# Will this change to a Trainium2 kernel pass its check?

The kernel runs 3 model parts in a row (vith, minicpm2, bitnet) on the 8 cores of one Trainium2 chip. It is written with Tile and Bass and kept as a source tree under src/, which a build step joins into one file. The check builds it, runs it in the instruction-level simulator with the race detector on, and compares the outputs with a reference. The source before the change passes.

## The change

~~~diff
--- a/src/bitnet/config.py
+++ b/src/bitnet/config.py
@@ -4,14 +4,14 @@
 HEADS = KV * GROUP
 QC, KC = D // 8, KV * E // 8
 QKV = QC + 2 * KC
+HALF, COLS = 64, (128, 128, 64)
 HIDDEN, HC, TILES = 3456, 432, 4
 PAIRS = MINE * KV
 SCALE = 0.088388348
-X1 = 1536
+X1, AGAIN = 1536, 1024
 SHARDS = {
     **{f"bitnet_w_{n}": (None, EIGHT) for n in ("q", "k", "v", "o", "gate", "up", "down")},
     "bitnet_k_past": (EIGHT, None, None, None), "bitnet_v_past": (EIGHT, None, None, None),
 }
-PACKED = [("bitnet_g_a", D), ("bitnet_g_m", D)]
-COLUMNS = [("bitnet_cos", 64, 64), ("bitnet_sin", 64, 64)]
+COLUMNS = [("bitnet_cos", 64, 64), ("bitnet_sin", 64, 64), ("bitnet_g_a", D, 128)]
 
--- a/src/bitnet/mlp.py
+++ b/src/bitnet/mlp.py
@@ -5,26 +5,31 @@
 from src.common.weave_cost import SOON, pe
 def up(k):
     k.stream.need("b.wg", "b.wu")
-    nc, hT = k.nc, k.kept["b.h2T"]
+    nc, (main, halves) = k.nc, k.kept["b.h2g"]
+    tiles = [main[:, r, BATCH * m : BATCH * m + BATCH] for r in range(8) for m in range(2)] + [halves[:, BATCH * (2 * i + 1) : BATCH * (2 * i + 2)] for i in range(4)]
     gate, upper = k.bank(FAST, [128, TILES, BATCH]), k.bank(FAST, [128, TILES, BATCH])
+    t, hidT = k.sbuf("b.gated", [128, TILES, BATCH], F32), k.sbuf("b.hidT", [128, TILES, BATCH])
+    parts = ((slice(0, 128), slice(0, TILES - 1)), (slice(0, HC % 128), slice(TILES - 1, TILES)))
     for ps, w in ((gate, k.kept["b.wg"]), (upper, k.kept["b.wu"])):
         for m in range(TILES):
             lo, hi = 128 * m, min(HC, 128 * m + 128)
             for f in range(KT):
-                nc.tensor.matmul(ps[: hi - lo, m, :], w[:, f, lo:hi], hT[:, f, :], start=f == 0, stop=f == KT - 1)
+                nc.tensor.matmul(ps[: hi - lo, m, :], w[:, f, lo:hi], tiles[f], start=f == 0, stop=f == KT - 1)
+        if ps is gate:
+            for part in parts:
+                r = k.kept["b.r2"][part[0], :].unsqueeze(1).to_broadcast([part[0].stop, part[1].stop - part[1].start, BATCH])
+                nc.vector.scalar_tensor_tensor(out=t[part], in0=gate[part], scalar=0.0, in1=r, op0=ALU.max, op1=ALU.mult)
+                nc.scalar.activation(out=t[part], in_=t[part], func=ACT.Square)
+                nc.vector.tensor_tensor(out=t[part], in0=t[part], in1=r, op=ALU.mult)
         yield pe(TILES * KT, BATCH)
-    r, t, hidT = k.sbuf("b.relu", [128, TILES, BATCH], F32), k.sbuf("b.gated", [128, TILES, BATCH], F32), k.sbuf("b.hidT", [128, TILES, BATCH])
-    for rows, tiles in ((slice(0, 128), slice(0, TILES - 1)), (slice(0, HC % 128), slice(TILES - 1, TILES))):
-        part = rows, tiles
-        nc.scalar.activation(out=r[part], in_=gate[part], func=ACT.Relu)
-        nc.vector.tensor_tensor(out=t[part], in0=r[part], in1=upper[part], op=ALU.mult)
-        nc.vector.tensor_tensor(out=hidT[part], in0=t[part], in1=r[part], op=ALU.mult)
+    for part in parts:
+        nc.vector.tensor_tensor(out=hidT[part], in0=t[part], in1=upper[part], op=ALU.mult)
     [hidg] = k.traffic.receive("f", [[128, 8, TILES * BATCH]])
     k.kept["b.hidg"] = hidg
     x, full = k.traffic.piece([hidg[:, :, : (TILES - 1) * BATCH], hidg[: HC % 128, :, (TILES - 1) * BATCH :]]), (TILES - 1) * BATCH
     x.gather(hidg[:, :, :full], hidT[:, : TILES - 1, :].rearrange("p m t -> p (m t)"), "R p c -> S p R c")
     x.gather(hidg[: HC % 128, :, full:], hidT[: HC % 128, TILES - 1, :], "R p c -> S p R c")
-    x.arrive(first=True)
+    x.arrive()
 def down(k):
     k.stream.need("b.wd")
     nc, hidg, w = k.nc, k.kept["b.hidg"], k.kept["b.wd"]
--- a/src/bitnet/norm.py
+++ b/src/bitnet/norm.py
@@ -1,26 +1,63 @@
 import concourse.bass as bass
 from src.bitnet import rows
-from src.bitnet.config import BATCH, D, KT, QC, X1
-from src.common import down, owner
-from src.common.group import FAST
+from src.bitnet.config import AGAIN, BATCH, COLS, D, HALF, KT, QC, X1
+from src.common import down, owner, transpose
+from src.common.group import FAST, place
+from src.common.kit import ALU, F32
 from src.common.weave import Wait
-from src.common.weave_cost import LANDED
+from src.common.weave_cost import LANDED, pe
 from src.minicpm2.config import CFG as MINICPM
+OWN = X1 // 128
+def _tile(x, f):
+    e, c = divmod(128 * f, X1 // 8)
+    n = min(128, X1 // 8 - c)
+    at = [X1 // 8 * place(e) + c] + [X1 // 8 * place(e + 1)] * (n < 128)
+    return [x[:, a : a + n] for a in at]
 def run(k):
-    nc, got, x = k.nc, k.traffic.slots["x"], k.sbuf("b.x", [128, D])
+    got = k.traffic.slots["x"]
     yield from down.sum_shares(k, MINICPM, FAST, k.kept["m.x1f"])
     k.traffic.receive("f", [])
     e = k.traffic.piece([got[:, :X1]])
     owner.gather_rows(e, got[:, :X1], k.kept["m.yf"][:, 0, :])
     e.arrive()
     yield Wait(LANDED)
+    x, gain = got[:BATCH, :X1], k.cols["bitnet_g_a"]
+    hT = k.kept["b.h1T"] = k.sbuf("b.h1T", [128, KT, BATCH])
+    rows.turn(k, [_tile(x, f) for f in range(8)], gain, hT, [(0, "dve"), (OWN, "dve")])
+    yield pe(8, BATCH)
+    rows.turn(k, [_tile(x, f) for f in range(8, OWN)], gain, hT, [(8, "act")])
+    yield pe(4, BATCH)
+def root(k):
+    x = k.traffic.slots["x"][:BATCH, :X1]
+    by, e = x.rearrange("t (j l c) -> t j l c", j=4, l=2), X1 // 8
+    rest = AGAIN - 5 * e
+    twice = [(by[:, :, 0, :], 2.0), (x[:, e : 2 * e], 2.0), (x[:, 3 * e : 3 * e + rest], 1.0)]
+    k.kept["b.r1"] = rows.root(k, ("b.ss", "b.j"), [by[:, 1:, 1, :]], twice)
+    yield 0.0
+def residual(k):
+    nc, x, got = k.nc, k.sbuf("b.x", [128, D]), k.traffic.slots["x"]
     to, from_ = owner.eighths(x[:BATCH, :X1], False), owner.eighths(got[:BATCH, :X1], True)
     nc.vector.tensor_copy(out=to[:, :, 0, :], in_=from_[:, :, 0, :])
     nc.scalar.copy(out=to[:, :, 1, :], in_=from_[:, :, 1, :])
-    nc.vector.tensor_copy(out=x[:BATCH, X1:], in_=x[:BATCH, : D - X1])
-    hT = k.kept["b.h1T"] = k.sbuf("b.h1T", [128, KT, BATCH])
-    yield from rows.turned_norm(k, ("b.ss", "b.hn"), x[:BATCH, :], k.packed["bitnet_g_a"], hT)
-    xres = k.kept["b.xres"] = k.sbuf("b.xres", [128, QC])
+    nc.vector.tensor_copy(out=x[:BATCH, X1:], in_=x[:BATCH, :AGAIN])
+    xres = k.sbuf("b.xres", [128, QC])
     pid = nc.scalar.partition_id()
     nc.scalar.dma_start(out=xres[:BATCH, :], in_=x[:BATCH, bass.ds(pid * QC, QC)])
+    yield 0.0
+    xT, xg, gain = k.sbuf("b.xT", [128, len(COLS), BATCH]), k.sbuf("b.xg", [128, len(COLS), BATCH]), k.kept["b.gain"]
+    ps = transpose.blocks(k, FAST, [xres[:BATCH, 128 * c : 128 * c + n] for c, n in enumerate(COLS)], rows=BATCH)
+    for c, n in enumerate(COLS):
+        nc.vector.tensor_copy(out=xT[:n, c, :], in_=ps[:n, c, :])
+        nc.vector.tensor_scalar(out=xg[:n, c, :], in0=ps[:n, c, :], scalar1=gain[:n, c : c + 1], scalar2=None, op0=ALU.mult)
+    k.kept.update({"b.xT": xT, "b.xg": xg})
+    yield 0.0
+def load_gain(k):
+    nc = k.nc
+    raw, out = k.sbuf("c.gain16", [128, len(COLS)]), k.sbuf("c.gain", [128, len(COLS)], F32)
+    mine = k.ins["bitnet_g_m"][:].rearrange("(r f) -> r f", r=8)[bass.ds(nc.gpsimd.partition_id(), 1), :].squeeze(0)
+    nc.gpsimd.memset(raw[:], 0.0)
+    nc.gpsimd.dma_start(out=raw[:, 0:2], in_=mine[: 2 * 128].rearrange("(m p) -> p m", p=128))
+    nc.gpsimd.dma_start(out=raw[:HALF, 2:3], in_=mine[2 * 128 :].rearrange("(m p) -> p m", p=HALF))
+    nc.gpsimd.tensor_copy(out=out[:], in_=raw[:])
+    k.kept["b.gain"] = out
 
--- a/src/bitnet/oproj.py
+++ b/src/bitnet/oproj.py
@@ -1,31 +1,51 @@
-from src.bitnet import rows
-from src.bitnet.config import BATCH, HEADS, KT, QC
+from src.bitnet.config import BATCH, COLS, D, HALF, HEADS, KT, QC
+from src.common import norms
 from src.common.group import FAST
-from src.common.kit import ALU, F32
+from src.common.kit import ACT, ALU, F32
 from src.common.weave import Wait
 from src.common.weave_cost import SOON, pe
 def run(k):
     k.stream.need("b.wo")
-    nc, w = k.nc, k.kept["b.wo"]
+    nc, w, gain = k.nc, k.kept["b.wo"], k.kept["b.gain"]
+    xT, xg = k.kept["b.xT"], k.kept["b.xg"]
     yield Wait(SOON)
-    mixo, half = k.sbuf("b.mixo", [128, HEADS, BATCH]), HEADS // 2
-    src = k.kept["b.mixg"][:].rearrange("p r (h j) -> p r h j", h=HEADS)
-    dst = mixo[:].rearrange("p h (r j) -> p r h j", r=8)
-    nc.vector.tensor_copy(out=dst[:, :, :half, :], in_=src[:, :, :half, :])
-    nc.scalar.copy(out=dst[:, :, half:, :], in_=src[:, :, half:, :])
-    ps = k.bank(FAST, [128, QC])
-    for f in range(KT):
-        nc.tensor.matmul(ps[:BATCH, :], mixo[:, f, :], w[:, f, :], start=f == 0, stop=f == KT - 1)
-    yield pe(KT, QC)
-    x1 = k.kept["b.x1"] = k.sbuf("b.x1", [128, QC], F32)
-    nc.vector.tensor_tensor(out=x1[:BATCH, :], in0=ps[:BATCH, :], in1=k.kept["b.xres"][:BATCH, :], op=ALU.add)
-    x1h = k.sbuf("b.x1h", [128, QC])
-    nc.scalar.copy(out=x1h[:BATCH, :], in_=x1[:BATCH, :])
-    [xg] = k.traffic.receive("f", [[128, 8, QC]])
-    e = k.traffic.piece([xg])
-    e.gather(xg[:BATCH, :, :], x1h[:BATCH, :], "R t c -> S t R c")
+    mix = k.kept["b.mixg"][:].rearrange("p r (h j) -> p r h j", h=HEADS)
+    ps, h = k.bank(FAST, [128, len(COLS), BATCH]), k.sbuf("b.h2", [128, len(COLS), BATCH])
+    main, halves = k.traffic.receive("f", [[128, 8, 2 * BATCH], [128, 9 * BATCH]])
+    k.kept["b.h2g"] = main, halves
+    e = k.traffic.piece([main, halves])
+    for c, n in enumerate(COLS):
+        for f in range(KT):
+            nc.tensor.matmul(ps[:n, c, :], w[:, f, 128 * c : 128 * c + n], mix[:, :, f, :], start=f == 0, stop=f == KT - 1)
+        nc.vector.scalar_tensor_tensor(out=h[:n, c, :], in0=ps[:n, c, :], scalar=gain[:n, c : c + 1], in1=xg[:n, c, :], op0=ALU.mult, op1=ALU.add)
+        if c == 1:
+            e.gather(main[:], h[:, :2, :].rearrange("p m t -> p (m t)"), "R p c -> S p R c")
+    by = lambda half: halves[HALF * half : HALF * half + HALF, BATCH * (1 - half) : BATCH * (9 - half)].rearrange("p (r t) -> p r t", r=8)
+    for half in range(2):
+        e.gather(by(half), h[:HALF, 2, :], "R p c -> S p R c")
     e.arrive()
-    yield Wait(SOON)
-    hT = k.kept["b.h2T"] = k.sbuf("b.h2T", [128, KT, BATCH])
-    yield from rows.turned_norm(k, ("b.ss2", "b.hm"), xg[:BATCH, :, :].rearrange("t r c -> t (r c)"), k.packed["bitnet_g_m"], hT)
+    yield pe(3 * KT, BATCH)
+    x1T, sq = k.sbuf("b.x1T", [128, len(COLS), BATCH], F32), k.sbuf("b.sq", [128, len(COLS), BATCH], F32)
+    for part in ((slice(0, 128), slice(0, 2)), (slice(0, HALF), slice(2, 3))):
+        nc.vector.tensor_tensor(out=x1T[part], in0=ps[part], in1=xT[part], op=ALU.add)
+        nc.scalar.activation(out=sq[part], in_=x1T[part], func=ACT.Square)
+    total, mine = k.bank(FAST, [1, BATCH]), k.sbuf("b.ss2", [1, BATCH], F32)
+    for c, n in enumerate(COLS):
+        nc.tensor.matmul(total[:], k.ones32[:n, 0:1], sq[:n, c, :], start=c == 0, stop=c == len(COLS) - 1)
+    nc.scalar.copy(out=mine[:1, :], in_=total[:])
+    got = k.traffic.sums
+    e = k.traffic.piece([got[:8, :BATCH]])
+    e.gather(got[:8, :BATCH], mine[:1, :], "R p c -> S (R p) c")
+    e.arrive()
+    ps, x1 = k.bank(FAST, [128, QC]), k.sbuf("b.x1", [128, QC], F32)
+    for c, n in enumerate(COLS):
+        nc.tensor.transpose(ps[:BATCH, 128 * c : 128 * c + n], x1T[:n, c, :], k.ident32[:n, :n])
+    nc.scalar.copy(out=x1[:BATCH, :], in_=ps[:BATCH, :])
+    k.kept["b.x1"] = x1
+def root(k):
+    ps, r = k.bank(FAST, [128, BATCH]), k.sbuf("b.r2", [128, BATCH], F32)
+    k.nc.tensor.matmul(ps[:], k.ones32[:8, :], k.traffic.sums[:8, :BATCH], start=True, stop=True)
+    norms.rstd(k, r[:], ps[:], scale=1.0 / D)
+    k.kept["b.r2"] = r
+    yield 0.0
 
--- a/src/bitnet/plan.py
+++ b/src/bitnet/plan.py
@@ -4,15 +4,14 @@
 REGIONS = [
     ("b.kn", PAIRS * 256, ("b.keys",)), ("b.kT", PAIRS * 256, attn), ("b.v", PAIRS * 256, attn), ("b.turn", 256, attn),
     *[(f"b.w{n}", KT * c * 2, qkv) for n, c in (("q", QC), ("kv", 2 * KC))], ("b.wo", KT * QC * 2, oproj), ("b.wg", KT * HC * 2, up), ("b.wu", KT * HC * 2, up), ("b.wd", 32 * QC * 2, down),
-    ("b.x", D * 2, norm), ("b.ss", 32, norm), ("b.hn", D * 2, norm), ("b.h1T", KT * BATCH * 2, qkv),
+    ("b.x", D * 2, ("b.res",)), ("b.ss", 32, qkv), ("b.ja", D, ("b.root",)), ("b.jd", D, ("b.root",)), ("b.h1T", KT * BATCH * 2, qkv),
     ("b.qkv", QKV * 2, attn),
     ("b.raw", 30 * MINE * 2, attn), ("b.q", NQ * 2, attn), ("b.kr", KV * MINE * 4, attn), ("b.prod", NQ * 2, attn), ("b.s", NQ * 4, attn),
     ("b.sm", 32, attn), *[(f"b.p{a}", 129 * 2, attn) for a in range(2)], *[(f"b.d{a}", 256, attn) for a in range(2)],
     ("b.pT", NQ * 2, attn), ("b.pv", NQ * 4, attn), ("b.mixT", NQ * 2, oproj),
-    ("b.mixo", HEADS * BATCH * 2, oproj),
-    ("b.xres", QC * 2, oproj), ("b.x1", QC * 4, down), ("b.x1h", QC * 2, oproj),
-    ("b.ss2", 32, oproj), ("b.hm", D * 2, oproj), ("b.h2T", KT * BATCH * 2, up),
-    ("b.relu", 4 * BATCH * 4, up), ("b.gated", 4 * BATCH * 4, up), ("b.hidT", 4 * BATCH * 2, down),
+    ("b.xres", QC * 2, ("b.res",)), ("b.xT", 3 * BATCH * 2, oproj), ("b.xg", 3 * BATCH * 2, oproj), ("b.h2", 3 * BATCH * 2, up), ("b.x1T", 3 * BATCH * 4, oproj),
+    ("b.sq", 3 * BATCH * 4, oproj), ("b.ss2", BATCH * 4, up), ("b.x1", QC * 4, down), ("b.r2", BATCH * 4, up),
+    ("b.gated", 4 * BATCH * 4, up), ("b.hidT", 4 * BATCH * 2, down),
     ("b.y", QC * 2, ("end",)),
 ]
 
--- a/src/bitnet/qkv.py
+++ b/src/bitnet/qkv.py
@@ -1,5 +1,6 @@
 from src.bitnet.config import BATCH, D, KC, KT, MINE, QC, QKV
 from src.common.group import FAST
+from src.common.kit import ACT, ALU
 from src.common.weave_cost import pe
 def run(k):
     k.stream.need("b.wq", "b.wkv")
@@ -14,7 +15,9 @@
             nc.tensor.matmul(to, hT[:, f, :], w[:, f, :], start=f == 0, stop=f == KT - 1)
         at += w.shape[2]
     yield pe(KT, QKV)
-    nc.vector.tensor_copy(out=qkv[:BATCH, :], in_=ps[:BATCH, :])
+    r = k.kept["b.r1"]
+    nc.vector.tensor_scalar(out=qkv[:BATCH, :QC], in0=ps[:BATCH, :QC], scalar1=r, scalar2=None, op0=ALU.mult)
+    nc.scalar.activation(out=qkv[:BATCH, QC:], in_=ps[:BATCH, QC:], func=ACT.Copy, scale=r)
     x, at = k.traffic.piece(got), 0
     for t, n in zip(got, (QC, KC, KC)):
         x.scatter(t[:MINE, :].rearrange("j (r f) -> j r f", r=8), qkv[:BATCH, at : at + n], "R (S j) f -> S j R f")
--- a/src/bitnet/rows.py
+++ b/src/bitnet/rows.py
@@ -1,30 +1,37 @@
-from src.bitnet.config import BATCH, D, KT
-from src.common import norms, transpose
+from src.bitnet.config import BATCH, D
+from src.common import norms
 from src.common.group import FAST
-from src.common.kit import ACT, ALU, F32
-from src.common.weave import Wait
-from src.common.weave_cost import pe
-HALF = D // 2
-def turned_norm(k, names, x, gain, dst):
-    nc = k.nc
-    ss, hn = names
-    t, h = k.sbuf(ss, [128, 4], F32), k.sbuf(hn, [128, D])
-    lo, hi = slice(0, HALF), slice(HALF, D)
-    norms.square_sum(k, t[:BATCH, 0:1], x[:, lo], h[:BATCH, lo])
-    nc.vector.tensor_tensor_reduce(out=h[:BATCH, hi], in0=x[:, hi], in1=x[:, hi], scale=1.0, scalar=0.0, op0=ALU.mult, op1=ALU.add, accum_out=t[:BATCH, 1:2])
-    nc.vector.tensor_tensor(out=t[:BATCH, 2:3], in0=t[:BATCH, 0:1], in1=t[:BATCH, 1:2], op=ALU.add)
-    r = t[:BATCH, 3:4]
-    norms.rstd(k, r, t[:BATCH, 2:3], scale=1.0 / D)
-    nc.vector.tensor_scalar(out=h[:BATCH, lo], in0=x[:, lo], scalar1=r, scalar2=None, op0=ALU.mult)
-    nc.scalar.activation(out=h[:BATCH, hi], in_=x[:, hi], func=ACT.Copy, scale=r)
-    yield Wait(1.5)
-    for first, n in ((0, 8), (8, 4), (12, 8)):
-        ps = transpose.blocks(k, FAST, [h[:BATCH, f : D : KT] for f in range(first, first + n)], rows=BATCH)
-        if n == 4:
-            for f in range(first, first + n):
-                nc.scalar.activation(out=dst[:, f, :], in_=ps[:, f - first, :], func=ACT.Copy, scale=gain[:, f : f + 1])
+from src.common.kit import ACT, ALU, BF16, F32
+def turn(k, parts, gain, dst, places):
+    nc, n = k.nc, len(parts)
+    ps = k.bank(FAST, [128, n, BATCH], BF16)
+    for j, runs in enumerate(parts):
+        for i, run in enumerate(runs):
+            m = run.shape[1]
+            nc.tensor.transpose(ps[m * i : m * i + m, j, :], run, k.ident[:BATCH, :BATCH])
+    for at, engine in places:
+        if engine == "act":
+            for j in range(n):
+                nc.scalar.activation(out=dst[:, at + j, :], in_=ps[:, j, :], func=ACT.Copy, scale=gain[:, at + j : at + j + 1])
         else:
-            by = gain[:, first : first + n].unsqueeze(2).to_broadcast([128, n, BATCH])
-            nc.vector.tensor_tensor(out=dst[:, first : first + n, :], in0=ps[:], in1=by, op=ALU.mult)
-        yield pe(n, BATCH)
+            by = gain[:, at : at + n].unsqueeze(2).to_broadcast([128, n, BATCH])
+            nc.vector.tensor_tensor(out=dst[:, at : at + n, :], in0=ps[:], in1=by, op=ALU.mult)
+def root(k, names, on_act, on_dve):
+    nc, (s, junk) = k.nc, names
+    n = len(on_act) + len(on_dve)
+    t = k.sbuf(s, [128, n + 2], F32)
+    size = lambda part: part.shape[1:] if len(part.shape) > 2 else (1, part.shape[1])
+    for j, part in enumerate(on_act):
+        a, b = size(part)
+        to = k.sbuf(f"{junk}a", [128, D // 2])[:BATCH, : a * b]
+        norms.square_sum(k, t[:BATCH, j : j + 1], part, to.rearrange("t (a b) -> t a b", a=a) if len(part.shape) > 2 else to)
+    for j, (part, factor) in enumerate(on_dve, len(on_act)):
+        a, b = size(part)
+        to = k.sbuf(f"{junk}d", [128, D // 2])[:BATCH, : a * b]
+        to = to.rearrange("t (a b) -> t a b", a=a) if len(part.shape) > 2 else to
+        nc.vector.tensor_tensor_reduce(out=to, in0=part, in1=part, scale=factor, scalar=0.0, op0=ALU.mult, op1=ALU.add, accum_out=t[:BATCH, j : j + 1])
+    total, r = t[:BATCH, n : n + 1], t[:BATCH, n + 1 : n + 2]
+    nc.vector.tensor_reduce(out=total, in_=t[:BATCH, :n], axis=norms.AXIS.X, op=ALU.add)
+    norms.rstd(k, r, total, scale=1.0 / D)
+    return r
 
--- a/src/bitnet/weights.py
+++ b/src/bitnet/weights.py
@@ -1,8 +1,8 @@
 from src.common.stream import Load
 KEYS = [Load("b.kn", "keys", "bitnet_k_past", beside=("b.kT",))]
 LOADS = [
-    Load("b.wq", "packed", "bitnet_w_q"), Load("b.wkv", "packed", "bitnet_w_k", "bitnet_w_v"),
+    Load("b.wq", "natural", "bitnet_w_q"), Load("b.wkv", "natural", "bitnet_w_k", "bitnet_w_v"),
     Load("b.v", "values", "bitnet_v_past"), Load("b.wo", "natural", "bitnet_w_o"),
-    Load("b.wg", "packed", "bitnet_w_gate"), Load("b.wu", "packed", "bitnet_w_up"), Load("b.wd", "by_core", "bitnet_w_down"),
+    Load("b.wg", "paired", "bitnet_w_gate"), Load("b.wu", "paired", "bitnet_w_up"), Load("b.wd", "by_core", "bitnet_w_down"),
 ]
 
--- a/src/common/consts.py
+++ b/src/common/consts.py
@@ -22,6 +22,8 @@
     nc = k.nc
     k.ident32 = k.sbuf("c.ident32", [128, 128], F32)
     nc.vector.tensor_copy(out=k.ident32[:], in_=k.ident[:])
+    k.ones32 = k.sbuf("c.ones32", [128, 128], F32)
+    nc.vector.memset(k.ones32[:], 1.0)
     k.swap = k.sbuf("c.swap", [128, 128])
     for j in range(4):
         nc.vector.tensor_copy(out=k.swap[:, 32 * j : 32 * j + 32], in_=k.ident[:, 32 * (j ^ 1) : 32 * (j ^ 1) + 32])
--- a/src/common/exchange.py
+++ b/src/common/exchange.py
@@ -1,18 +1,21 @@
 from contextlib import contextmanager
+from src.common.kit import F32
 CHIP = [list(range(8))]
 PIECES, SENDS = 38, 28
 HELD_BACK = 9
 SLOTS = {"f": (7680, 6144), "m": (6144, 6144), "l": (3072, 3072)}
 HELD = {"x": 3072}
+SUMS = 384
 WHOLE = {"v": (512, 1280), "m": (512, 1536)}
 _BYTES = {**{f"{c}{n}": size for c, sizes in SLOTS.items() for n, size in enumerate(sizes)}, **HELD}
-REGIONS = [(f"x.{name}", size, ("end",)) for name, size in _BYTES.items()]
+REGIONS = [*[(f"x.{name}", size, ("end",)) for name, size in _BYTES.items()], ("x.sums", SUMS, ("end",))]
 class Traffic:
     def __init__(self, k):
         self.k, self.taken, self.open, self.turn = k, 0, [], dict.fromkeys(SLOTS, 1)
         self.slots = {name: k.sbuf(f"x.{name}", [128, size // 2]) for name, size in _BYTES.items()}
         self.whole = {name: k.nc.dram_tensor(f"{name}_whole", list(shape), k.bf16, addr_space="Shared") for name, shape in WHOLE.items()}
-        self.outs = [*(t[:] for t in self.slots.values()), *(t[:, :] for t in self.whole.values())]
+        self.sums = k.sbuf("x.sums", [128, SUMS // 4], F32)
+        self.outs = [*(t[:] for t in self.slots.values()), self.sums[:], *(t[:, :] for t in self.whole.values())]
     def receive(self, chain, shapes):
         self.turn[chain] = turn = 1 - self.turn[chain]
         views, at = [], 0
--- a/src/common/norms.py
+++ b/src/common/norms.py
@@ -1,4 +1,4 @@
-from src.common.kit import ACT, ALU, EXP, F32
+from src.common.kit import ACT, ALU, AXIS, EXP, F32
 def rstd(k, out, var, scale=1.0):
     k.tables(EXP)
     k.nc.scalar.activation(out=out, in_=var, func=ACT.Ln, scale=scale, bias=k.eps[: out.shape[0], :])
--- a/src/common/stream.py
+++ b/src/common/stream.py
@@ -39,13 +39,28 @@
             parts.append((t[:, at : at + full, :], src[: 128 * full, :].rearrange("(m p) c -> p m c", p=128)))
             parts.append((t[:rest, at + full : at + full + 1, :], src[128 * full :, :].unsqueeze(1)))
         return t, parts
+    def paired(self, region, name):
+        w = self.k.ins[name]
+        part = w.shape[0] // 8
+        t = self._tile(region, [128, w.shape[0] // 128, w.shape[1]])
+        parts = [(t[:, 2 * r : 2 * r + 2, :], w[part * r : part * r + 256, :].rearrange("(m p) c -> p m c", p=128)) for r in range(8)]
+        for half in range(2):
+            src = w[:, :].rearrange("(i r f) c -> r f i c", r=2, f=part)[half, 256:, :, :]
+            parts.append((t[64 * half : 64 * half + 64, 16:, :], src))
+        return t, parts
     def keys(self, region, name):
         rows = self.k.ins[name][:, :, :, :].rearrange("j h s e -> (j h s) e")
         return self._whole(region, rows.rearrange("(m p r) e -> p m (r e)", p=128, r=2))
     def values(self, region, name):
         return self._whole(region, self.k.ins[name][:, :, :, :].rearrange("j h s e -> s (j h) e"))
-    def natural(self, region, name, rows=128):
-        return self._whole(region, self.k.ins[name][:, :].rearrange("(t p) c -> p t c", p=rows))
+    def natural(self, region, *names, rows=128):
+        from_, at, parts = [self.k.ins[n] for n in names], 0, []
+        t = self._tile(region, [128, from_[0].shape[0] // rows, sum(w.shape[1] for w in from_)])
+        for w in from_:
+            n = w.shape[1]
+            parts += self._by_tiles(t[:rows, :, at : at + n], w[:, :].rearrange("(t p) c -> p t c", p=rows))
+            at += n
+        return t, parts
     def packed(self, region, *names):
         from_, at, parts = [self.k.ins[n] for n in names], 0, []
         t = self._tile(region, [128, from_[0].shape[0] // 128, sum(w.shape[1] for w in from_)])
--- a/src/schedule.py
+++ b/src/schedule.py
@@ -30,12 +30,11 @@
 SHARDS = {**v_config.SHARDS, **m_config.SHARDS, **b_config.SHARDS}
 COLUMNS = [*v_config.COLUMNS, *b_config.COLUMNS]
 OWN_ROWS = [*v_config.OWN_ROWS, *m_config.OWN_ROWS]
-PACKED = b_config.PACKED
 OWN_BYTES = 2 * sum(n // 8 for _, n in OWN_ROWS)
 ALWAYS = [("c.ident", 256), ("c.ident32", 512), ("c.ones", 256), ("c.cols", 512), ("c.eps", 32), ("c.masks", 512), ("c.swap", 256),
-          ("c.unit", 512), ("c.own", OWN_BYTES), ("c.widen", 10 * 256), ("c.packed", 4 * sum(n // 128 for _, n in PACKED))]
+          ("c.unit", 512), ("c.own", OWN_BYTES), ("c.widen", 10 * 256), ("c.ones32", 512), ("c.gain", 16)]
 LONG = ["b.turn", "m.turn", "m.q", "m.k", "m.v", *[f"v.{n}{g.tag}" for g in GROUPS for n in ("mz", "xres")], "v.qk", "v.v"]
-FIRST = [("c.cols16", 256), ("c.eighths", OWN_BYTES), ("c.spread", 256), ("c.packed16", 2 * sum(n // 128 for _, n in PACKED))]
+FIRST = [("c.cols16", 256), ("c.eighths", OWN_BYTES), ("c.spread", 256), ("c.gain16", 8)]
 REGIONS = [*[(n, b, ("end",)) for n, b in ALWAYS], *[(n, b, ("prepare",)) for n, b in FIRST], *v_plan.REGIONS, *m_plan.REGIONS, *b_plan.REGIONS, *exchange.REGIONS]
 def _start(k):
     k.packed = {}
@@ -47,7 +46,7 @@
     v_weights.load_residual(k)
     columns = consts.load_columns(k, "c.cols", COLUMNS, k.nc.gpsimd)
     m_rotation.load(k)
-    k.packed.update(consts.packed_columns(k, "c.packed", PACKED, k.nc.gpsimd))
+    b_norm.load_gain(k)
     for g in GROUPS:
         owner.blank_mix(k, v_config.CFG, g)
     m_rotation.spread(k)
@@ -84,6 +83,7 @@
 def _out(c, g):
     return f"out.{c.tag}{g.tag}", down.deliver, (c, g)
 V, M = v_config.CFG, m_config.CFG
+ROOTS = [("b.root", b_norm.root, ()), ("b.res", b_norm.residual, ()), ("b.root2", b_oproj.root, ())]
 SIDE = [("prepare", _prepare, ()), ("turns", _prepare_rotations, ()), ("b.keys", b_cache.turn, ())]
 OUTS = [_out(c, g) for c in (V, M) for g in GROUPS]
 STORES = [("to.v", down.store, (V, GROUPS, 0)), *[(f"to.m{g.tag}", down.store, (M, (g,), 1)) for g in GROUPS]]
@@ -105,17 +105,17 @@
   m.in.l m.qkv.m
 b.norm:2
   m.att.m m.qkv.l m.att.l:5
-b.norm:1 ~4 b.norm +b.v
-b.qkv
+b.norm b.root +b.v
+b.qkv b.res:1
   m.att.l +b.wo m.mid.m out.vf out.vm out.vl
 b.attn
-  m.mid.l +b.wg +b.wu +b.wd m.mlp.m:4 out.mf to.v to.mf
-b.oproj:3
-  m.mlp.m:5 m.mlp.l:7
-b.oproj b.up
-  m.mlp.m m.mlp.l m.out.m out.mm to.mm
+  m.mid.l +b.wg +b.wu +b.wd b.res m.mlp.m:4 out.mf to.v to.mf
+b.oproj
+  m.mlp.m:5 m.mlp.l:5
+b.root2 b.up
+  m.mlp.m m.mlp.l
 b.down
-  m.out.l out.ml to.b to.ml
+  m.out.m out.mm to.mm m.out.l out.ml to.b to.ml
 """
 def _chain(k, stages):
     return [(stage, partial(function, k, *args)) for stage, function, args in stages]
@@ -126,5 +126,5 @@
     with k.tc.manual_schedule(), exchange.traffic(k):
         _start(k)
         over("start")
-        follow(ORDER, [_chain(k, c) for c in (LEAD, _fill(MIDDLE), _fill(LAST), SIDE, OUTS, STORES)], over, k.stream.load, partial(warm.up, k, g=FAST))
+        follow(ORDER, [_chain(k, c) for c in (LEAD, _fill(MIDDLE), _fill(LAST), SIDE, ROOTS, OUTS, STORES)], over, k.stream.load, partial(warm.up, k, g=FAST))
 
~~~

## Review

No result has been printed yet. The order text and the chains are changed in the second part of src/schedule.py. How are the stages followed there, and what do the old lines of the order say?

~~~text
$ cat -n src/schedule.py | sed -n '81,135p'
81	        (f"m.qkv.{t}", m_qkv.run, a), (f"m.att.{t}", m_attention.run, a), (f"m.mid.{t}", m_mid.run, a), (f"m.mlp.{t}", m_mlp.run, a),
82	        (f"m.out.{t}", m_mlp.out, a),
83	    ]
84	def _out(c, g):
85	    return f"out.{c.tag}{g.tag}", down.deliver, (c, g)
86	V, M = v_config.CFG, m_config.CFG
87	SIDE = [("prepare", _prepare, ()), ("turns", _prepare_rotations, ()), ("b.keys", b_cache.turn, ())]
88	OUTS = [_out(c, g) for c in (V, M) for g in GROUPS]
89	STORES = [("to.v", down.store, (V, GROUPS, 0)), *[(f"to.m{g.tag}", down.store, (M, (g,), 1)) for g in GROUPS]]
90	LOADS = [*v_weights.LOADS, *b_weights.KEYS, *m_weights.LOADS, *b_weights.LOADS]
91	ORDER = """
92	v.att.f:2 ~3 v.att.f:2 ~1 v.att.f:2 ~1 v.att.f
93	  v.att.m:5 v.att.l:3 v.att.m:1 prepare v.att.m:5 v.att.l:1 turns v.att.m v.att.l
94	v.mid.f:3 ~1 v.mid.f:1 ~2 v.mid.f
95	  +m.wa +m.wb +m.wv +b.kn ~4 v.mid.m:5 ~1 v.mid.m
96	v.mlp.f
97	  v.mid.l:4 ~1 v.mid.l +m.wo v.mlp.m:6
98	m.in.f
99	  b.keys +m.wg +m.wu v.mlp.m:2
100	m.qkv.f m.att.f
101	  v.mlp.m v.mlp.l:6 +m.wdown
102	m.mid.f:3 ~1 m.mid.f
103	  v.mlp.l +b.wq +b.wkv m.in.m
104	m.mlp.f
105	  m.in.l m.qkv.m
106	b.norm:2
107	  m.att.m m.qkv.l m.att.l:5
108	b.norm:1 ~4 b.norm +b.v
109	b.qkv
110	  m.att.l +b.wo m.mid.m out.vf out.vm out.vl
111	b.attn
112	  m.mid.l +b.wg +b.wu +b.wd m.mlp.m:4 out.mf to.v to.mf
113	b.oproj:3
114	  m.mlp.m:5 m.mlp.l:7
115	b.oproj b.up
116	  m.mlp.m m.mlp.l m.out.m out.mm to.mm
117	b.down
118	  m.out.l out.ml to.b to.ml
119	"""
120	def _chain(k, stages):
121	    return [(stage, partial(function, k, *args)) for stage, function, args in stages]
122	def run(k):
123	    def over(stage):
124	        k.arena.over(stage, k.traffic.give_back)
125	    k.arena.reserve([n for n, *_ in (*exchange.REGIONS, *ALWAYS)] + LONG)
126	    with k.tc.manual_schedule(), exchange.traffic(k):
127	        _start(k)
128	        over("start")
129	        follow(ORDER, [_chain(k, c) for c in (LEAD, _fill(MIDDLE), _fill(LAST), SIDE, OUTS, STORES)], over, k.stream.load, partial(warm.up, k, g=FAST))
~~~

src/schedule.py lines 122-129 showed that regions end through k.arena.over(stage) with k.traffic.give_back. How does src/common/exchange.py count pieces, sends and receive turns, and what orders a landing with its readers?

~~~text
$ cat -n src/common/exchange.py | sed -n '1,66p'
1	from contextlib import contextmanager
2	CHIP = [list(range(8))]
3	PIECES, SENDS = 38, 28
4	HELD_BACK = 9
5	SLOTS = {"f": (7680, 6144), "m": (6144, 6144), "l": (3072, 3072)}
6	HELD = {"x": 3072}
7	WHOLE = {"v": (512, 1280), "m": (512, 1536)}
8	_BYTES = {**{f"{c}{n}": size for c, sizes in SLOTS.items() for n, size in enumerate(sizes)}, **HELD}
9	REGIONS = [(f"x.{name}", size, ("end",)) for name, size in _BYTES.items()]
10	class Traffic:
11	    def __init__(self, k):
12	        self.k, self.taken, self.open, self.turn = k, 0, [], dict.fromkeys(SLOTS, 1)
13	        self.slots = {name: k.sbuf(f"x.{name}", [128, size // 2]) for name, size in _BYTES.items()}
14	        self.whole = {name: k.nc.dram_tensor(f"{name}_whole", list(shape), k.bf16, addr_space="Shared") for name, shape in WHOLE.items()}
15	        self.outs = [*(t[:] for t in self.slots.values()), *(t[:, :] for t in self.whole.values())]
16	    def receive(self, chain, shapes):
17	        self.turn[chain] = turn = 1 - self.turn[chain]
18	        views, at = [], 0
19	        for shape in shapes:
20	            n = 1
21	            for m in shape[1:]:
22	                n *= m
23	            view = self.slots[f"{chain}{turn}"][:, at : at + n]
24	            views.append(view if len(shape) == 2 else view.rearrange("p (a b) -> p a b", a=shape[1]))
25	            at += (n + 15) // 16 * 16
26	        return views
27	    def slot_of(self, view):
28	        return next(t for t in self.slots.values() if t[:].tensor.name == view.tensor.name)
29	    def piece(self, outs):
30	        one = Piece(self.k, self.handle, self.handle.sems[self.taken], self.handle.sems[PIECES + self.taken % SENDS], list(outs))
31	        self.taken += 1
32	        self.open.append(one)
33	        if len(self.open) > HELD_BACK:
34	            self.open.pop(0).settle()
35	        return one
36	    def give_back(self, regions):
37	        late = [one for one in self.open if any(one.reads(r) for r in regions)]
38	        for one in late:
39	            one.settle()
40	        self.open = [one for one in self.open if one not in late]
41	    def close(self):
42	        for one in self.open:
43	            one.settle()
44	class Piece:
45	    def __init__(self, k, handle, landed, sent, outs):
46	        self.k, self.handle, self.landed, self.sent, self.outs = k, handle, landed, sent, outs
47	        self.due, self.sources, self.each = 0, [], k.nc.gpsimd.remote_dma_broadcast_local_sem_inc
48	    def _send(self, out, in_, **word):
49	        self.due += self.handle.remote_dma_broadcast_einops(out, in_, remote_sem=self.landed, local_sem=self.sent, **word)
50	        self.sources.append(in_)
51	    def gather(self, out, in_, pattern, **sizes):
52	        self._send(out, in_, repeat=pattern, sizes=sizes or None)
53	    def scatter(self, out, in_, pattern, **sizes):
54	        self._send(out, in_, rearrange=pattern, sizes=sizes or None)
55	    def arrive(self, first=False):
56	        self.handle.wait_inc(self.landed, self.due, acquire=self.outs, block_collective=first)
57	    def settle(self):
58	        self.handle.wait_inc(self.sent, len(self.sources) * self.each, acquire_for_writing=self.sources, block_collective=True)
59	    def reads(self, region):
60	        return any(s.tensor.name.startswith(region.replace(".", "_") + "_") for s in self.sources)
61	@contextmanager
62	def traffic(k):
63	    k.traffic = Traffic(k)
64	    with k.tc.collective(replica_groups=CHIP, shared_outs=k.traffic.outs, sems=PIECES + SENDS) as k.traffic.handle:
65	        yield
66	        k.traffic.close()
~~~

Hazards named from src/common/exchange.py lines 3-59: a thirty-ninth piece would reach a sent semaphore; slots f0, f1 and x may be overwritten before remote reads; arrive loses first=True. Which lines create pieces, receive slots and settle or arrive?

~~~text
$ grep -rnE 'piece\(|receive\(|slots\[|arrive\(|slot_of|\.whole|give_back|\.gather\(|\.scatter\(' src
src/minicpm2/mlp.py:18:        slot = k.traffic.slot_of(h)
src/schedule.py:124:        k.arena.over(stage, k.traffic.give_back)
src/common/down.py:6:    got = k.kept[f"{c.tag}.got{g.tag}"] = k.traffic.receive(g.tag, [[128, 8, c.e]] * g.n)
src/common/down.py:19:        x = k.traffic.piece([got[n]])
src/common/down.py:20:        x.scatter(got[n][:], part[:], "R (S u) (o f) -> S (o u) R f", o=8)
src/common/down.py:21:        x.arrive()
src/common/down.py:36:    x = k.traffic.piece([rows])
src/common/down.py:39:    x.arrive()
src/common/down.py:51:    return k.traffic.whole[c.tag][128 * g.first : 128 * g.first + g.tokens, :]
src/common/owner.py:9:    [mixg] = k.traffic.receive(g.tag, [[128, g.n, c.e]])
src/common/owner.py:11:    x = k.traffic.piece([mixg])
src/common/owner.py:12:    x.scatter(mixg[:], mix[:], "R (S u) i f -> S (R u) i f")
src/common/owner.py:13:    x.arrive()
src/common/owner.py:36:        [k.kept[key]] = k.traffic.receive(g.tag, [[128, g.n * 8, c.kt * 16]])
src/common/owner.py:40:    x = k.traffic.piece([out])
src/common/owner.py:41:    x.gather(out, hT[:].rearrange("p f u -> p (f u)"), "R p c -> S p R c")
src/common/owner.py:42:    x.arrive()
src/common/owner.py:46:    x.gather(out, rows, "R (o u) f -> S (R u) (o f)", o=8)
src/common/exchange.py:14:        self.whole = {name: k.nc.dram_tensor(f"{name}_whole", list(shape), k.bf16, addr_space="Shared") for name, shape in WHOLE.items()}
src/common/exchange.py:15:        self.outs = [*(t[:] for t in self.slots.values()), *(t[:, :] for t in self.whole.values())]
src/common/exchange.py:16:    def receive(self, chain, shapes):
src/common/exchange.py:23:            view = self.slots[f"{chain}{turn}"][:, at : at + n]
src/common/exchange.py:27:    def slot_of(self, view):
src/common/exchange.py:29:    def piece(self, outs):
src/common/exchange.py:36:    def give_back(self, regions):
src/common/exchange.py:55:    def arrive(self, first=False):
src/vith/mlp.py:17:        k.pipeline.product("v_up", ps[:], pairs, "act", gelu, [w, k.traffic.slot_of(h), k.all_columns], [hid, ps])
src/bitnet/norm.py:10:    nc, got, x = k.nc, k.traffic.slots["x"], k.sbuf("b.x", [128, D])
src/bitnet/norm.py:12:    k.traffic.receive("f", [])
src/bitnet/norm.py:13:    e = k.traffic.piece([got[:, :X1]])
src/bitnet/norm.py:15:    e.arrive()
src/bitnet/mlp.py:22:    [hidg] = k.traffic.receive("f", [[128, 8, TILES * BATCH]])
src/bitnet/mlp.py:24:    x, full = k.traffic.piece([hidg[:, :, : (TILES - 1) * BATCH], hidg[: HC % 128, :, (TILES - 1) * BATCH :]]), (TILES - 1) * BATCH
src/bitnet/mlp.py:25:    x.gather(hidg[:, :, :full], hidT[:, : TILES - 1, :].rearrange("p m t -> p (m t)"), "R p c -> S p R c")
src/bitnet/mlp.py:26:    x.gather(hidg[: HC % 128, :, full:], hidT[: HC % 128, TILES - 1, :], "R p c -> S p R c")
src/bitnet/mlp.py:27:    x.arrive(first=True)
src/bitnet/mlp.py:41:    [k.kept["b.yg"]] = [yg] = k.traffic.receive("f", [[128, 8, QC]])
src/bitnet/mlp.py:42:    x = k.traffic.piece([yg])
src/bitnet/mlp.py:43:    x.gather(yg[:BATCH, :, :], y[:BATCH, :], "R t c -> S t R c")
src/bitnet/mlp.py:44:    x.arrive()
(52 lines in all)
~~~

The order of pieces per stage also depends on the shared stages. How many yields and sends does src/common/down.py have, and which slots does sum_shares read?

~~~text
$ cat -n src/common/down.py | sed -n '1,51p'
1	from src.common import owner
2	from src.common.kit import ALU
3	from src.common.weave import Wait
4	from src.common.weave_cost import BIG, LANDED, pe
5	def scatter_shares(k, c, g, hid, w):
6	    got = k.kept[f"{c.tag}.got{g.tag}"] = k.traffic.receive(g.tag, [[128, 8, c.e]] * g.n)
7	    for n, i in enumerate(g.tiles):
8	        part = k.sbuf(f"{c.tag}.part{i}", [128, c.d])
9	        chains = []
10	        for j in range(4):
11	            pairs = []
12	            for m in range(c.tiles):
13	                columns = w[: c.rows, m, :].rearrange("p (l j c) -> p j l c", l=2, j=4)[:, j]
14	                pairs.append((hid[: c.rows, m, 128 * n : 128 * n + 128], columns))
15	            chains.append((slice(2 * c.e * j, 2 * c.e * (j + 1)), pairs))
16	        for two in (chains[:2], chains[2:]):
17	            k.pipeline.columns(f"{c.tag}_down", two, [k.bank(g, [128, 2 * c.e]) for _ in two], part, [hid, w])
18	            yield pe(2 * c.tiles, 2 * c.e)
19	        x = k.traffic.piece([got[n]])
20	        x.scatter(got[n][:], part[:], "R (S u) (o f) -> S (o u) R f", o=8)
21	        x.arrive()
22	    yield Wait(LANDED if g.leads else BIG)
23	def sum_shares(k, c, g, x1):
24	    nc, got = k.nc, k.kept[f"{c.tag}.got{g.tag}"]
25	    y = k.kept[f"{c.tag}.y{g.tag}"] = k.sbuf(f"{c.tag}.y{g.tag}", [128, g.n, c.e])
26	    for t in range(g.n):
27	        ps = k.bank(g, [128, c.e])
28	        for r in range(8):
29	            nc.tensor.matmul(ps[:], k.ident[:], got[t][:, r, :], start=r == 0, stop=r == 7)
30	        nc.vector.scalar_tensor_tensor(out=y[:, t, :], in0=ps[:], scalar=c.branch, in1=x1[:, t, :], op0=ALU.mult, op1=ALU.add)
31	        yield pe(8, c.e)
32	    k.kept[f"{c.tag}.summed{g.tag}"] = True
33	def deliver(k, c, g):
34	    k.stream.need(f"{c.tag}.summed{g.tag}")
35	    y, rows = k.kept[f"{c.tag}.y{g.tag}"], _rows(k, c, g)
36	    x = k.traffic.piece([rows])
37	    for t in range(g.n):
38	        owner.gather_rows(x, rows[128 * t : 128 * t + 128, :], y[:, t, :])
39	    x.arrive()
40	    yield 0.0
41	def store(k, c, groups, n):
42	    if "pid" not in k.kept:
43	        k.kept["pid"] = k.nc.sync.partition_id()
44	    with k.tc.If(k.kept["pid"] == 0):
45	        for g in groups:
46	            to, from_ = owner.eighths(k.outs[n][128 * g.first : 128 * g.first + g.tokens, :], False), owner.eighths(_rows(k, c, g), True)
47	            for l in range(2):
48	                k.nc.sync.dma_start(out=to[:, :, l, :], in_=from_[:, :, l, :])
49	    yield 0.0
50	def _rows(k, c, g):
51	    return k.traffic.whole[c.tag][128 * g.first : 128 * g.first + g.tokens, :]
~~~

src/common/down.py lines 5-31 showed one yield per group tile in sum_shares, and pieces per tile in scatter_shares. The grep over src pointed to src/common/owner.py lines 9-46 for mixing and gathering. How do owner.eighths, gather_rows and the turn order read and write the slots?

~~~text
$ cat -n src/common/owner.py | sed -n '1,48p'
1	from src.common.kit import ALU, F32
2	from src.common.weave_cost import pe
3	def blank_mix(k, c, g):
4	    t = k.kept[f"{c.tag}.mz{g.tag}"] = k.sbuf(f"{c.tag}.mz{g.tag}", [128, c.kt, g.n, 48])
5	    k.nc.gpsimd.memset(t[:], 0.0)
6	def turn(k, c, out, rows):
7	    k.nc.vector.transpose(out=out.rearrange("p (l b) u -> p b l u", l=2), in_=rows.rearrange("p (e b) -> p b e", b=c.nb))
8	def send_mix(k, c, g, mix):
9	    [mixg] = k.traffic.receive(g.tag, [[128, g.n, c.e]])
10	    k.kept[f"{c.tag}.mixg{g.tag}"] = mixg
11	    x = k.traffic.piece([mixg])
12	    x.scatter(mixg[:], mix[:], "R (S u) i f -> S (R u) i f")
13	    x.arrive()
14	def turned_mix(k, c, g):
15	    mz, mixg = k.kept[f"{c.tag}.mz{g.tag}"], k.kept[f"{c.tag}.mixg{g.tag}"]
16	    for t in range(g.n):
17	        turn(k, c, mz[:, :, t, 16:32], mixg[:, t, :])
18	    return mz
19	def output_product(k, c, g, mz, w, residual, sums=None):
20	    nc = k.nc
21	    x1 = k.kept[f"{c.tag}.x1{g.tag}"] = k.sbuf(f"{c.tag}.x1{g.tag}", [128, g.n, c.e], F32)
22	    for t in range(g.n):
23	        ps = k.bank(g, [128, c.e])
24	        for f in range(c.kt):
25	            for half in range(2):
26	                for j in range(4):
27	                    at = c.e * (4 * half + j)
28	                    first, last = f == half == 0, f == c.kt - 1 and half == 1
29	                    nc.tensor.matmul(ps[32 * j : 32 * j + 32, :], mz[:, f, t, 16 - 16 * half : 48 - 16 * half], w[:, f, at : at + c.e], start=first, stop=last)
30	        kw = {} if sums is None else {"accum_out": sums[:, t : t + 1]}
31	        nc.vector.scalar_tensor_tensor(out=x1[:, t, :], in0=ps[:], scalar=c.branch, in1=residual[:, t, :], op0=ALU.mult, op1=ALU.add, **kw)
32	        yield pe(8 * c.kt, 40)
33	def gather_turned(k, c, g, name, t, h):
34	    key = f"{c.tag}.{name}g{g.tag}"
35	    if t == 0:
36	        [k.kept[key]] = k.traffic.receive(g.tag, [[128, g.n * 8, c.kt * 16]])
37	    hT = k.sbuf(f"{c.tag}.{name}T{g.tag}{t}", [128, c.kt, 16])
38	    turn(k, c, hT[:], h)
39	    out = k.kept[key][:, 8 * t : 8 * t + 8, :]
40	    x = k.traffic.piece([out])
41	    x.gather(out, hT[:].rearrange("p f u -> p (f u)"), "R p c -> S p R c")
42	    x.arrive()
43	def tokens(g, gathered, f):
44	    return gathered[:, :, 16 * f : 16 * f + 16]
45	def gather_rows(x, out, rows):
46	    x.gather(out, rows, "R (o u) f -> S (R u) (o f)", o=8)
47	def eighths(rows, in_place_order):
48	    return rows.rearrange("t (j l c) -> t j l c" if in_place_order else "t (l j c) -> t j l c", j=4, l=2)
~~~

src/common/owner.py lines 47-48 give place 2j plus l. How many pieces do the callers in src create against PIECES, 38?

~~~text
$ grep -rnE 'traffic\.piece\(|gather_turned\(|send_mix\(|scatter_shares\(|GROUPS = |class Group|Group\(|def place' src
src/minicpm2/mlp.py:24:    yield from down.scatter_shares(k, CFG, g, hid, k.kept["m.wdown"])
src/minicpm2/enter.py:14:    yield from norms.own_rms(k, g, "m.n1", x, k.own["minicpm2_g_a"], D, lambda t, h: owner.gather_turned(k, CFG, g, "h1", t, h))
src/minicpm2/mid.py:12:    yield from norms.own_rms(k, g, "m.n2", x1, k.own["minicpm2_g_m"], D, lambda t, h: owner.gather_turned(k, CFG, g, "h2", t, h))
src/minicpm2/attention.py:41:    owner.send_mix(k, CFG, g, mix)
src/common/down.py:5:def scatter_shares(k, c, g, hid, w):
src/common/down.py:19:        x = k.traffic.piece([got[n]])
src/common/down.py:36:    x = k.traffic.piece([rows])
src/common/owner.py:8:def send_mix(k, c, g, mix):
src/common/owner.py:11:    x = k.traffic.piece([mixg])
src/common/owner.py:33:def gather_turned(k, c, g, name, t, h):
src/common/owner.py:40:    x = k.traffic.piece([out])
src/common/group.py:4:def place(eighth):
src/common/group.py:7:class Group:
src/common/group.py:23:ALL = Group("a", (0, 1, 2, 3), (0, 1, 2, 3, 4, 5, 6, 7))
src/common/group.py:24:FAST = Group("f", (0,), (0, 1, 2))
src/common/group.py:25:MIDDLE = Group("m", (1, 2), (3, 4, 5))
src/common/group.py:26:LAST = Group("l", (3,), (6, 7))
src/common/group.py:27:GROUPS = (FAST, MIDDLE, LAST)
src/vith/mlp.py:19:    yield from down.scatter_shares(k, CFG, g, hid, k.kept["v.wdown"])
src/vith/mid.py:15:    send = lambda t, h: owner.gather_turned(k, CFG, g, "h2", t, h)
src/vith/attention.py:42:    owner.send_mix(k, CFG, g, mix)
src/build.py:181:    def place(name):
src/bitnet/norm.py:13:    e = k.traffic.piece([got[:, :X1]])
src/bitnet/mlp.py:24:    x, full = k.traffic.piece([hidg[:, :, : (TILES - 1) * BATCH], hidg[: HC % 128, :, (TILES - 1) * BATCH :]]), (TILES - 1) * BATCH
src/bitnet/mlp.py:42:    x = k.traffic.piece([yg])
src/bitnet/attention.py:79:    x = k.traffic.piece([mixg])
src/bitnet/qkv.py:18:    x, at = k.traffic.piece(got), 0
src/bitnet/oproj.py:25:    e = k.traffic.piece([xg])
~~~

How does src/common/group.py divide the tiles into groups, and what does place return?

~~~text
$ cat -n src/common/group.py | sed -n '1,27p'
1	from dataclasses import dataclass
2	HEADS = ("hbm", "core_a", "core_b")
3	EIGHT = ("core_a", "core_b", "hbm")
4	def place(eighth):
5	    return 2 * (eighth % 4) + eighth // 4
6	@dataclass(frozen=True)
7	class Group:
8	    tag: str
9	    tiles: tuple
10	    banks: tuple
11	    @property
12	    def n(self):
13	        return len(self.tiles)
14	    @property
15	    def leads(self):
16	        return self.tag == "f"
17	    @property
18	    def first(self):
19	        return self.tiles[0]
20	    @property
21	    def tokens(self):
22	        return 128 * len(self.tiles)
23	ALL = Group("a", (0, 1, 2, 3), (0, 1, 2, 3, 4, 5, 6, 7))
24	FAST = Group("f", (0,), (0, 1, 2))
25	MIDDLE = Group("m", (1, 2), (3, 4, 5))
26	LAST = Group("l", (3,), (6, 7))
27	GROUPS = (FAST, MIDDLE, LAST)
~~~

Pieces counted from the printed callers: per tile mid and down for four tiles in V, and in, mid and down in M, mix per group, six deliveries and six in BitNet, so 11 + 15 + 6 + 6 = 38 before and 39 after, against PIECES 38. When do the sources of m.mid.l end in src/minicpm2/plan.py?

~~~text
$ cat -n src/minicpm2/plan.py | sed -n '1,28p'
1	from src.common.group import GROUPS
2	from src.minicpm2.config import COLS, D, KT, MINE, MT, WIDTH
3	E = D // 8
4	ALL = lambda s: tuple(f"{s}.{g.tag}" for g in GROUPS)
5	def _group(g):
6	    t, n = g.tag, g.n
7	    enter, qkv, att, mid, mlp = ((f"m.{s}.{t}",) for s in ("in", "qkv", "att", "mid", "mlp"))
8	    return [
9	        (f"m.x{t}", n * E * 2, mid), (f"m.n1s{t}", 2 * n * 4, enter), (f"m.n1j{t}", E * 4, enter), (f"m.n1h{t}", n * E * 2, enter),
10	        *[(f"m.h1T{t}{i}", KT * 32, mid) for i in range(n)],
11	        *[(f"m.{s}{j}{t}", n * b, qkv) for s, b in (("raw", 256), ("ra", 512), ("rb", 512)) for j in range(2)], (f"m.vT{t}", n * 256, qkv),
12	        (f"m.negmax{t}", n * MINE * 2, att), (f"m.rs{t}", MINE * 4, att), *[(f"m.p{j}{t}", 4 * MINE * 256, att) for j in range(2)],
13	        (f"m.mix{t}", n * COLS * 2, mlp), (f"m.mixg{t}", n * E * 2, mid), (f"m.mz{t}", n * KT * 96, mid),
14	        (f"m.x1{t}", n * E * 4, ("b.norm",) if t == "f" else (f"m.out.{t}",)),
15	        (f"m.n2s{t}", 2 * n * 4, mid), (f"m.n2j{t}", E * 4, mid), (f"m.n2h{t}", n * E * 2, mid),
16	        *[(f"m.h2T{t}{i}", KT * 32, (f"out.m{t}",)) for i in range(n)],
17	        *[(f"m.silu{j}{t}", n * 512, mlp) for j in range(2)], (f"m.hid{t}", MT * n * 256, mlp),
18	        *[(f"m.part{i}", D * 2, (f"out.m{t}",)) for i in g.tiles],
19	        (f"m.y{t}", n * E * 2, ("end",)),
20	    ]
21	REGIONS = [
22	    *[(f"m.w{n}", KT * c * 2, ALL("m.qkv")) for n, c in (("a", 2 * WIDTH), ("b", 2 * WIDTH), ("v", WIDTH))],
23	    *[(f"m.{n}{s}", 4 * w * 2, ("turns",)) for n in ("cos", "sin") for s, w in (("", 32), ("4", 128))], ("m.turn", 2048, ALL("m.qkv")),
24	    ("m.q", 4 * MINE * 256, ALL("m.att")), ("m.k", 1024, ALL("m.att")), ("m.v", 4 * (WIDTH + 1) * 2, ALL("m.att")),
25	    ("m.wo", KT * D * 2, ALL("m.mid")),
26	    ("m.wg", KT * 960, ALL("m.mlp")), ("m.wu", KT * 960, ALL("m.mlp")), ("m.wdown", MT * D * 2, ALL("m.mlp")),
27	    *[r for g in GROUPS for r in _group(g)],
28	]
~~~

The index of each piece depends on yields. At which yield do the up product and the down scatter of src/minicpm2/mlp.py begin, so that m.mlp.m:4 and m.mlp.l:5 can be placed?

~~~text
$ cat -n src/minicpm2/mlp.py | sed -n '1,26p'
1	from functools import partial
2	from src.common import down, owner
3	from src.common.kit import ACT, ALU, F32, SILU
4	from src.common.weave import Wait
5	from src.common.weave_cost import BIG, LANDED, pe
6	from src.minicpm2.config import CFG, KT, MT, ROWS
7	def run(k, g):
8	    k.stream.need("m.wg", "m.wu", "m.wdown")
9	    nc, h, ws = k.nc, k.kept[f"m.h2g{g.tag}"], (k.kept["m.wg"], k.kept["m.wu"])
10	    yield Wait(LANDED if g.leads else BIG)
11	    hid = k.sbuf(f"m.hid{g.tag}", [128, MT, g.tokens])
12	    for m in range(MT):
13	        both, columns = [k.bank(g, [128, g.tokens]) for _ in ws], slice(ROWS * m, ROWS * m + ROWS)
14	        gate, upper = ([(w[:, f, columns], owner.tokens(g, h, f)) for f in range(KT)] for w in ws)
15	        s = k.sbuf(f"m.silu{m % 2}{g.tag}", [128, g.tokens], F32)
16	        silu = partial(nc.scalar.activation, out=s[:ROWS, :], in_=both[0][:ROWS, :], func=ACT.Silu)
17	        gated = partial(nc.vector.tensor_tensor, out=hid[:ROWS, m, :], in0=s[:ROWS, :], in1=both[1][:ROWS, :], op=ALU.mult)
18	        slot = k.traffic.slot_of(h)
19	        k.tables(SILU)
20	        k.pipeline.product("m_gate", both[0][:ROWS, :], gate, "act", silu, [ws[0], slot], [s, both[0]])
21	        yield pe(KT, g.tokens)
22	        k.pipeline.product("m_up", both[1][:ROWS, :], upper, "dve", gated, [ws[1], slot, s], [hid, both[1]])
23	        yield pe(KT, g.tokens)
24	    yield from down.scatter_shares(k, CFG, g, hid, k.kept["m.wdown"])
25	def out(k, g):
26	    yield from down.sum_shares(k, CFG, g, k.kept[f"m.x1{g.tag}"])
~~~

The number of sends per tile depends on own_rms. Does own_rms in src/common/norms.py call its send once for each tile, and at which yields?

~~~text
$ cat -n src/common/norms.py | sed -n '1,53p'
1	from src.common.kit import ACT, ALU, EXP, F32
2	def rstd(k, out, var, scale=1.0):
3	    k.tables(EXP)
4	    k.nc.scalar.activation(out=out, in_=var, func=ACT.Ln, scale=scale, bias=k.eps[: out.shape[0], :])
5	    k.nc.scalar.activation(out=out, in_=out, func=ACT.Exp, scale=-0.5)
6	class Moments:
7	    def __init__(self, k, region, x, n):
8	        self.k, self.x, self.n, self.count = k, x, n, -(-n // 512)
9	        self.t = k.sbuf(region, [128, self.count * 6 + 2], F32)
10	        self.mv = self.t[:, 6 * self.count : 6 * self.count + 2]
11	    def parts(self, first, last):
12	        for j in range(first, last):
13	            self.k.nc.vector.bn_stats(out=self.t[:, 6 * j : 6 * j + 6], in_=self.x[:, 512 * j : min(self.n, 512 * j + 512)])
14	    def close(self):
15	        self.k.nc.vector.bn_aggr(out=self.mv, in_=self.t[:, 0 : 6 * self.count])
16	        rstd(self.k, self.mv[:, 1:2], self.mv[:, 1:2])
17	def square_sum(k, out, x, scratch):
18	    k.nc.scalar.activation(out=scratch, in_=x, func=ACT.Square, accum_out=out)
19	def own_rms(k, g, name, x, gain, d, send):
20	    nc, e = k.nc, x.shape[2]
21	    s, junk = k.sbuf(f"{name}s{g.tag}", [128, 2 * g.n], F32), k.sbuf(f"{name}j{g.tag}", [128, e], F32)
22	    for t in range(g.n):
23	        square_sum(k, s[:, t : t + 1], x[:, t, :], junk[:])
24	    ps = k.bank(g, [128, g.n])
25	    nc.tensor.matmul(ps[:], k.unit[:].rearrange("p o u -> p (o u)"), s[:, : g.n], start=True, stop=True)
26	    r = s[:, g.n :]
27	    rstd(k, r, ps[:], scale=1.0 / d)
28	    yield 0.1
29	    h = k.sbuf(f"{name}h{g.tag}", [128, g.n, e])
30	    for t in range(g.n):
31	        nc.vector.scalar_tensor_tensor(out=h[:, t, :], in0=x[:, t, :], scalar=r[:, t : t + 1], in1=gain, op0=ALU.mult, op1=ALU.mult)
32	        send(t, h[:, t, :])
33	        yield 0.0
34	def own_layer_norm(k, g, name, x, sums, gain, bias, d, send):
35	    nc, e = k.nc, x.shape[2]
36	    unit = k.unit[:].rearrange("p o u -> p (o u)")
37	    s, junk = k.sbuf(f"{name}s{g.tag}", [128, 3 * g.n], F32), k.sbuf(f"{name}j{g.tag}", [128, e], F32)
38	    minus, sq, r = (s[:, g.n * j : g.n * j + g.n] for j in range(3))
39	    ps = k.bank(g, [128, g.n])
40	    nc.tensor.matmul(ps[:], unit, sums, start=True, stop=True)
41	    nc.vector.tensor_scalar(out=minus, in0=ps[:], scalar1=-1.0 / d, scalar2=None, op0=ALU.mult)
42	    for t in range(g.n):
43	        nc.scalar.activation(out=junk[:], in_=x[:, t, :], func=ACT.Square, bias=minus[:, t : t + 1], accum_out=sq[:, t : t + 1])
44	    yield 0.1
45	    ps = k.bank(g, [128, g.n])
46	    nc.tensor.matmul(ps[:], unit, sq, start=True, stop=True)
47	    rstd(k, r, ps[:], scale=1.0 / d)
48	    h = k.sbuf(f"{name}h{g.tag}", [128, g.n, e])
49	    for t in range(g.n):
50	        nc.vector.scalar_tensor_tensor(out=junk[:], in0=x[:, t, :], scalar=minus[:, t : t + 1], in1=gain, op0=ALU.add, op1=ALU.mult)
51	        nc.vector.scalar_tensor_tensor(out=h[:, t, :], in0=junk[:], scalar=r[:, t : t + 1], in1=bias, op0=ALU.mult, op1=ALU.add)
52	        send(t, h[:, t, :])
53	        yield 0.0
~~~

The index of the pieces created after m.mid.l can depend on chunk counts. What is MT?

~~~text
$ grep -rnE 'MT = |MT, |TILES = |"v\.y|\(f"v\.y|v\.part|v\.h[12]T|peak|usable|yield' src
src/minicpm2/config.py:7:MT, ROWS = 4, 120
src/minicpm2/config.py:10:CFG = Prompt("m", D, ROWS, MT, BRANCH)
src/minicpm2/mlp.py:6:from src.minicpm2.config import CFG, KT, MT, ROWS
src/minicpm2/mlp.py:10:    yield Wait(LANDED if g.leads else BIG)
src/minicpm2/mlp.py:11:    hid = k.sbuf(f"m.hid{g.tag}", [128, MT, g.tokens])
src/minicpm2/mlp.py:21:        yield pe(KT, g.tokens)
src/minicpm2/mlp.py:23:        yield pe(KT, g.tokens)
src/minicpm2/mlp.py:24:    yield from down.scatter_shares(k, CFG, g, hid, k.kept["m.wdown"])
src/minicpm2/mlp.py:26:    yield from down.sum_shares(k, CFG, g, k.kept[f"m.x1{g.tag}"])
src/minicpm2/plan.py:2:from src.minicpm2.config import COLS, D, KT, MINE, MT, WIDTH
src/minicpm2/enter.py:8:    yield from down.sum_shares(k, VITH, g, k.kept[f"v.x1d{g.tag}"])
src/minicpm2/enter.py:11:        widen.widen(k, g, k.kept["widen"], k.kept[f"v.y{g.tag}"][:, t, :], x[:, t, :])
src/minicpm2/enter.py:12:        yield 0.6
src/minicpm2/enter.py:13:    yield Wait(out(g))
src/minicpm2/enter.py:14:    yield from norms.own_rms(k, g, "m.n1", x, k.own["minicpm2_g_a"], D, lambda t, h: owner.gather_turned(k, CFG, g, "h1", t, h))
src/minicpm2/mid.py:7:    yield Wait(LANDED)
src/minicpm2/mid.py:9:    yield from owner.output_product(k, CFG, g, mz, k.kept["m.wo"], k.kept[f"m.x{g.tag}"])
src/minicpm2/mid.py:11:    yield Wait(out(g))
src/minicpm2/mid.py:12:    yield from norms.own_rms(k, g, "m.n2", x1, k.own["minicpm2_g_m"], D, lambda t, h: owner.gather_turned(k, CFG, g, "h2", t, h))
src/minicpm2/attention.py:10:    yield Wait(out(g))
src/minicpm2/attention.py:20:            yield pe(2, n // 2 + 64)
src/minicpm2/attention.py:21:        yield Wait(out(g, 0.3))
src/minicpm2/attention.py:23:    yield Wait(out(g))
src/minicpm2/attention.py:33:            yield pe(1 + (i == j), 384)
src/minicpm2/attention.py:34:        yield Wait(out(g, 0.6))
src/minicpm2/attention.py:40:        yield pe(MINE * (i + 1), WIDTH)
src/minicpm2/qkv.py:32:    yield Wait(LANDED if g.leads else BIG)
src/minicpm2/qkv.py:39:                yield pe(6, g.tokens)
src/minicpm2/qkv.py:40:        yield pe(6, g.tokens)
src/minicpm2/qkv.py:47:    yield pe(KT, g.tokens)
src/schedule.py:65:    yield 0.5
src/schedule.py:69:    yield 1.0
src/common/down.py:18:            yield pe(2 * c.tiles, 2 * c.e)
src/common/down.py:22:    yield Wait(LANDED if g.leads else BIG)
src/common/down.py:31:        yield pe(8, c.e)
src/common/down.py:40:    yield 0.0
src/common/down.py:49:    yield 0.0
src/common/owner.py:32:        yield pe(8 * c.kt, 40)
src/common/arena.py:6:        self.pool, self.count, self.peak = pool, 0, 0
src/common/arena.py:32:            self.peak = max(self.peak, sum(n for _, n in self.live.values()))
(86 lines in all)
~~~

MT is 4 at src/minicpm2/config.py line 7, so m.mlp.m:4 plus :5 ends before the scatter. The source of the attention piece and the reads of the qkv slots decide slot reuse. Do the lines of src/bitnet/attention.py up to 81 read every received slice before the mix is sent?

~~~text
$ cat -n src/bitnet/attention.py | sed -n '10,81p'
10	    first = GROUP * MINE * h + j
11	    return ap[:, first : first + MINE * (GROUP - 1) + 1 : MINE]
12	def _rotated(k):
13	    nc, (qg, kg, vg) = k.nc, k.kept["b.qkvg"]
14	    blocks = [t[:MINE, E * h : E * h + E] for t, n in ((qg, HEADS), (kg, KV), (vg, KV)) for h in range(n)]
15	    pt = transpose.blocks(k, FAST, blocks, rows=MINE)
16	    raw = k.kept["b.raw"] = k.sbuf("b.raw", [128, 30 * MINE])
17	    nc.vector.tensor_copy(out=raw[:], in_=pt[:].rearrange("p h j -> p (h j)"))
18	    yield pe(30, MINE)
19	    ps = k.bank(FAST, [128, 25 * MINE])
20	    nc.tensor.matmul(ps[:], k.kept["b.turn"][:], raw[:, : 25 * MINE], start=True, stop=True)
21	    q, kr, prod = k.sbuf("b.q", [128, NQ]), k.sbuf("b.kr", [128, KV, MINE], F32), k.sbuf("b.prod", [128, NQ])
22	    nc.vector.tensor_copy(out=q[:], in_=ps[:, :NQ])
23	    nc.scalar.copy(out=kr[:].rearrange("p h j -> p (h j)"), in_=ps[:, NQ:])
24	    per = lambda t: t.rearrange("p (h g j) -> p h g j", h=KV, g=GROUP)
25	    nc.vector.tensor_tensor(out=per(prod[:]), in0=per(ps[:, :NQ]), in1=kr[:].unsqueeze(2).to_broadcast([128, KV, GROUP, MINE]), op=ALU.mult)
26	    return q, prod
27	def run(k):
28	    k.stream.need("b.kT")
29	    nc, kT = k.nc, k.kept["b.kT"]
30	    yield Wait(SOON)
31	    q, prod = yield from _rotated(k)
32	    sT = k.bank(FAST, [128, NQ])
33	    for h in range(KV):
34	        for j in range(MINE):
35	            nc.tensor.matmul(_of_pair(sT, h, j), kT[:, 128 * (KV * j + h) : 128 * (KV * j + h) + 128], _of_pair(q, h, j), start=True, stop=True)
36	    s32 = k.sbuf("b.s", [128, NQ], F32)
37	    nc.vector.tensor_copy(out=s32[:], in_=sT[:])
38	    yield pe(60, 4)
39	    logits = k.bank(FAST, [128, 2, 129])
40	    for a in range(2):
41	        rows = slice(HALF * a, HALF * a + HALF)
42	        nc.tensor.transpose(logits[:HALF, a, :128], s32[:, rows], k.ident32[:])
43	        nc.tensor.matmul(logits[:HALF, a, 128:129], prod[:, rows], k.ones[:, 0:1], start=True, stop=True)
44	    st = k.sbuf("b.sm", [128, 8], F32)
45	    most, bias, total, inv = (st[:HALF, 2 * j : 2 * j + 2] for j in range(4))
46	    nc.vector.tensor_reduce(out=most, in_=logits[:HALF, :, :], axis=AXIS.X, op=ALU.max, negate=True)
47	    nc.vector.tensor_scalar(out=bias, in0=most, scalar1=SCALE, scalar2=None, op0=ALU.mult)
48	    probs, ds = [], []
49	    for a in range(2):
50	        p = k.sbuf(f"b.p{a}", [128, 129])
51	        k.tables(EXP)
52	        nc.scalar.activation(out=p[:HALF, :], in_=logits[:HALF, a, :], func=ACT.Exp, scale=SCALE, bias=bias[:, a : a + 1], accum_out=total[:, a : a + 1])
53	        probs.append(p)
54	    nc.vector.reciprocal(out=inv, in_=total)
55	    for a in range(2):
56	        d = k.sbuf(f"b.d{a}", [128, 128])
57	        nc.vector.tensor_scalar(out=d[:HALF, :HALF], in0=k.ident[:HALF, :HALF], scalar1=inv[:, a : a + 1], scalar2=None, op0=ALU.mult)
58	        ds.append(d)
59	    both = k.bank(FAST, [128, 2, NQ])
60	    for a in range(2):
61	        rows = slice(HALF * a, HALF * a + HALF)
62	        nc.tensor.matmul(both[:, 0, rows], probs[a][:HALF, :128], ds[a][:HALF, :HALF], start=True, stop=True)
63	        nc.tensor.matmul(both[:, 1, rows], probs[a][:HALF, 128:129].to_broadcast([HALF, 128]), ds[a][:HALF, :HALF], start=True, stop=True)
64	    pT, pv = k.sbuf("b.pT", [128, NQ]), k.sbuf("b.pv", [128, NQ], F32)
65	    nc.vector.tensor_copy(out=pT[:], in_=both[:, 0, :])
66	    own = k.kept["b.raw"][:, 25 * MINE :].rearrange("p (h j) -> p h j", h=KV).unsqueeze(2).to_broadcast([128, KV, GROUP, MINE])
67	    per = lambda t: t.rearrange("p (h g j) -> p h g j", h=KV, g=GROUP)
68	    nc.vector.tensor_tensor(out=per(pv[:]), in0=per(both[:, 1, :]), in1=own, op=ALU.mult)
69	    k.stream.need("b.v")
70	    v, mix = k.kept["b.v"], k.bank(FAST, [128, NQ])
71	    for h in range(KV):
72	        for j in range(MINE):
73	            nc.tensor.matmul(_of_pair(mix, h, j), v[:, KV * j + h, :], _of_pair(pT, h, j), start=True, stop=True)
74	    yield pe(60, 4)
75	    mixT = k.sbuf("b.mixT", [128, NQ])
76	    nc.vector.tensor_tensor(out=mixT[:], in0=mix[:], in1=pv[:], op=ALU.add)
77	    [mixg] = k.traffic.receive("f", [[128, 8, NQ]])
78	    k.kept["b.mixg"] = mixg
79	    x = k.traffic.piece([mixg])
80	    x.gather(mixg[:], mixT[:], "R p c -> S p R c")
81	    x.arrive()
~~~

Attention lines 14-81 use the qkv slots before the mix. What does the check report for the changed kernel?

## Verdict

1. The change gives b.oproj two pieces, the halves piece and the sums piece, where it had one. PIECES, SENDS stay 38, 28.
2. Pieces before: V 3 + 4 + 4 = 11, M 4 + 3 + 4 + 4 = 15, deliveries 6, BitNet 6, total 38. Now 39.
3. exchange.py line 30 takes sems[taken] for landings and sems[38 + taken % 28] for sends. The last piece, index 38 (out.ml), therefore lands on sems[38], which counts the sends of pieces 0 and 28.
4. By ORDER, piece 28 is the gather of m.mid.l. Its source m.h2Tl0 ends at out.ml (plan.py line 16), so its settle comes late: by HELD_BACK at the earliest, likely after piece 38. Before, landing and sent semaphores were disjoint. Now the local increment of piece 28 and the peers' increments of piece 38 can meet one wait. This hazard fires, likely as a semaphore race.
5. Slots f0, f1: hidT follows arrivals of main and halves, and each peer sends halves after its last mixg read; y follows hidg, so losing first=True is closed. Slot x is named in norm.py alone; sums is new.
6. Columns: eighths and place agree (owner.py 47-48, group.py 4-5). The memory peak was not summed; it stays open, weighed low.

Forecast: semaphore race.

## The check

~~~text
tile_stack_vith_minicpm2_bitnet.py: 45 modules, 1681 lines
E   concourse.bass_interp.WorkerRaceCondition: Worker process crashed during simulation: 1 (exit code 1)
E   Worker 1 raised bass_rust.SemaphoreRace: SP (I-9142) waits for semaphore $152 collective_38_88 >= 48, which can be met by Pool (I-3586) (incremented it to 32), core 4 (I-4502) (incremented it to 36), core 2 (I-4502) (incremented it to 40), core 5 (I-4502) (incremented it to 44), core 6 (I-4502) (incremented it to 48) and also by core 4 (I-4502) (incremented it to 36), core 2 (I-4502) (incremented it to 40), core 5 (I-4502) (incremented it to 44), core 6 (I-4502) (incremented it to 48), core 0 (I-4502) (incremented it to 52), core 3 (I-4502) (incremented it to 56), core 1 (I-4502) (incremented it to 60), core 7 (I-4502) (incremented it to 64): on hardware the wait may pass after either.
1 failed
~~~

## Finding the cause

The message names slot 38 and a threshold of 48, with one Pool increment to 32 and one increment by 4 from each of the eight cores. PIECES is to become 39. Does lib/concourse/tile.py limit how many semaphores a collective's sems may take?

~~~text
$ grep -rnE 'num_collective_sem|collective_sem|sems: int|sems=|len\(.*ring|too many|semaphores (are|left|free)' lib/concourse/tile.py
(library or docs, not printed)
~~~

The semaphore limits are not yet printed. The ring of collective semaphores may be sized in the kernel's own source. Which lines of src set PIECES, SENDS or a number of collective semaphores?

~~~text
$ grep -rnE 'PIECES|SENDS|HELD_BACK|sems|semaphore|TileContext' src
src/common/stream.py:10:        self.ring = [k.tc.alloc_semaphore(f"load{n}") for n in range(AHEAD)]
src/common/exchange.py:4:PIECES, SENDS = 38, 28
src/common/exchange.py:5:HELD_BACK = 9
src/common/exchange.py:33:        one = Piece(self.k, self.handle, self.handle.sems[self.taken], self.handle.sems[PIECES + self.taken % SENDS], list(outs))
src/common/exchange.py:36:        if len(self.open) > HELD_BACK:
src/common/exchange.py:67:    with k.tc.collective(replica_groups=CHIP, shared_outs=k.traffic.outs, sems=PIECES + SENDS) as k.traffic.handle:
src/common/pipeline.py:4:        self.made, self.acted, self.dved = (k.tc.alloc_semaphore(f"{name}{n}") for name in ("made", "acted", "dved"))
~~~

src sets the count in src/common/exchange.py lines 4 and 67 alone; the tile.py grep pointed to collective_slots_wanted at line 2110 and the ring at 2124-2151. Can the ring grow from 66 to 67 semaphores there?

~~~text
$ cat -n lib/concourse/tile.py | sed -n '2108,2165p'
(library or docs, not printed)
~~~

The grep pointed to lib/concourse/tile.py line 1492 for the documented meaning of collective_sem_count. What does it say of more semaphores than the ring holds and of the pool they come from?

~~~text
$ cat -n lib/concourse/tile.py | sed -n '1488,1510p'
(library or docs, not printed)
~~~

tile.py lines 1492-1495 let a collective raise the ring to its own count, up to NUM_COLLECTIVE_SEM_LANES. What value has that constant in lib/concourse, and does 39 + 28 = 67 exceed it?

~~~text
$ grep -rnE NUM_COLLECTIVE_SEM_LANES lib/concourse
(library or docs, not printed)
~~~

The grep in lib/concourse shows tile.py line 2042 as the test against NUM_COLLECTIVE_SEM_LANES, but no value. Do the documents give a number for the collective semaphore ring or its limit?

~~~text
$ grep -rnE 'SEM_LANES|collective_sem_count|semaphores.*(at most|ring of|lanes|limit)' docs
(nothing)
~~~

The documents give no number for NUM_COLLECTIVE_SEM_LANES, so the limit remains unseen. The patch keeps the send slots at 28 and gives the thirty-ninth piece a landing slot of its own. Does the kernel build with 67 slots and pass?

The message names SP waiting for slot 38 at >= 48, reachable through one Pool increment to 32 plus peers' increments of four, or through the increments of all eight cores, core 0 included. The change gives b.oproj two pieces, the halves and the sums (the added k.traffic.piece([got[:8, :BATCH]])), so 39 pieces are created while src/common/exchange.py line 4 keeps PIECES at 38. In piece, line 33, index 38 makes sems[38] the landing slot of the last piece, out.ml; sems[PIECES + 0] is that very slot and counts the sends of pieces 0 and 28. Terms: 16 from piece 0, 16 from piece 28, 32 from eight cores, 64 in all. The read of the last delivery by SP waits for 16 + 32 = 48, which the send of piece 28 and only part of the arrivals also reach.

~~~diff
--- a/src/common/exchange.py
+++ b/src/common/exchange.py
@@ -1,7 +1,7 @@
 from contextlib import contextmanager
 from src.common.kit import F32
 CHIP = [list(range(8))]
-PIECES, SENDS = 38, 28
+PIECES, SENDS = 39, 28
 HELD_BACK = 9
 SLOTS = {"f": (7680, 6144), "m": (6144, 6144), "l": (3072, 3072)}
 HELD = {"x": 3072}
~~~

The kernel likely passes: each of the 39 pieces lands on slots 0 to 38, and the sends count on slots 39 to 66. The remaining risk is that the limit on collective semaphores, whose value was not seen, is below 67, which the build would refuse.

~~~text
tile_stack_vith_minicpm2_bitnet.py: 45 modules, 1681 lines
Relative error of output 0 in the simulator: 3.727e-03
Relative error of output 1 in the simulator: 4.155e-03
Relative error of output 2 in the simulator: 7.010e-03
1 passed
~~~

## Why

The change gives b.oproj a second piece, for the sums, so 39 pieces are created where there were 38, while PIECES in src/common/exchange.py stayed at 38. Traffic.piece therefore lands piece index 38, the out.ml delivery, on sems[38]; sems[PIECES + 0] is that same semaphore and counts the sends of pieces 0 and 28. The check raised SemaphoreRace on collective_38_88: SP waited for 48, which a Pool increment to 32 and increments of 4 from four cores could meet; the message's other list names all eight cores. Changing only PIECES to 39 separated the two ranges, and the check passed.

In these runs the kernel passed where PIECES equalled the number of pieces created, 38 before the change and 39 after the patch, and failed with 39 pieces against 38.

Read before the verdict: src/schedule.py:81-135, src/common/exchange.py:1-66, src/common/down.py:1-51, src/common/owner.py:1-48, src/common/group.py:1-27, src/minicpm2/plan.py:1-28, src/minicpm2/mlp.py:1-26, src/common/norms.py:1-53, src/bitnet/attention.py:10-81.
